# Will this change to a Trainium2 kernel pass its check?

The kernel runs 4 model parts in a row (deberta, fastc, griffin, zamba) on the 8 cores of one Trainium2 chip. It is written with Tile and Bass and kept as a source tree under src/, which a build step joins into one file. The check builds it, runs it in the instruction-level simulator with the race detector on, and compares the outputs with a reference. The source before the change passes.

## The change

~~~diff
--- a/src/common/sems.py
+++ b/src/common/sems.py
@@ -1,5 +1,5 @@
 from types import SimpleNamespace
-COUNTS = {"pe": 7, "act": 5, "dve": 7, "pool": 4}
+COUNTS = {"pe": 7, "act": 5, "dve": 8, "pool": 4}
 NORM = {"tallied": ("dve", 3), "rooted": ("pool", 0), "shifted": ("dve", 4), "centred_d": ("dve", 5), "centred_a": ("act", 3),
         "flipped": ("pe", 5), "fed_d": ("dve", 6), "fed_a": ("act", 4)}
 class Sems:
--- a/src/schedule.py
+++ b/src/schedule.py
@@ -117,46 +117,47 @@
 def zamba(g):
     z, sp = g.zamba, g.nc.sync
     g.nc.gpsimd.memset(z.raw[:, :, 0:3], 0.0)
-    with Exchange(g.tc, [*gr_sends.parts_outs(g, 0), *za_sends.enter_outs(g), *gr_sends.parts_outs(g, 1), gr_sends.y2(g, 0), *de_sends.rows_outs(g)]) as x:
+    outs = [*gr_sends.parts_outs(g, 0), *za_sends.enter_outs(g), *gr_sends.parts_outs(g, 1), gr_sends.y2(g, 0), *de_sends.rows_outs(g), gr_sends.y2(g, 1)]
+    with Exchange(g.tc, outs) as x:
         gr_mlp.wide(g, 0)
         gr_mlp.narrow(g, 0)
         gr_sends.parts(g, x, 0, 0)
         gr_mlp.wide(g, 1, za_load.Join(g, 31, range(0, 2), 1))
-        gr_mlp.narrow(g, 1, za_load.Join(g, 31, range(2, 4), 2))
         gr_mlp.add_up(g, 0)
         za_sends.features(g, x, 1)
         za_enter.squares(g, g.griffin.yt0)
         za_sends.squares(g, x, 2, z.sums)
         gr_mlp.by_rows(g, 0)
+        gr_mlp.narrow(g, 1, za_load.Join(g, 31, range(2, 4), 2))
         tables.fetch(g, ACT.Softplus)
+        za_load.finish_join(g, 31)
+        gr_sends.features(g, x, 0, 4)
         gr_sends.parts(g, x, 1, 3)
-        gr_sends.features(g, x, 0, 4)
         de_sends.rows(g, x, 5)
-    za_load.finish_join(g, 31)
-    za_load.join(g, 29)
-    stream.sent(g, 8.0)
-    za_close.residual(g)
-    stream.feed(g, 32, 33)
-    store(g, 2, slice(0, 256))
-    for i in range(2):
-        store(g, i, slice(0, 768))
-    za_enter.run(g, gr_mlp.Sum(g, 1, 3, 6, 3))
-    za_mix.run(g)
-    with Exchange(g.tc, [*za_sends.outs_outs(g), *za_sends.close_outs(g), gr_sends.y2(g, 1)]) as x:
+        stream.sent(g, 8.0)
+        za_close.residual(g)
+        stream.feed(g, 32, 33)
+        store(g, 2, slice(0, 256))
+        for i in range(2):
+            store(g, i, slice(0, 768))
+        za_enter.run(g, gr_mlp.Sum(g, 1, 3, 6, 3), za_load.Join(g, 29, range(4), 4, 6))
+        za_mix.run(g)
+        gr_mlp.by_rows(g, 1)
+        gr_sends.features(g, x, 1, 6)
+    with Exchange(g.tc, [*za_sends.outs_outs(g), *za_sends.close_outs(g)]) as x:
         za_close.project(g, 0)
         za_sends.outs(g, x, 0, 1)
         za_close.squares(g)
         za_sends.squares(g, x, 0, z.sums2)
         za_close.project(g, 1)
         za_sends.outs(g, x, 1, 2)
-        gr_mlp.by_rows(g, 1)
-        gr_sends.features(g, x, 1, 6)
         za_close.root(g)
         for n in range(3):
             za_close.finish(g, n)
             za_sends.columns(g, x, n, 3 + n)
-    store(g, 2, slice(256, 512))
-    for (q, cols, _), y in zip(za_close.PARTS, z.all_y):
+    for n, ((q, cols, _), y) in enumerate(zip(za_close.PARTS, z.all_y)):
         out = g.outs[3][q * 128 : (q + 1) * 128, :].rearrange("p (r c) -> p r c", r=8)
         sp.dma_start(out=out[:, :, cols], in_=y[:])
+        if n == 0:
+            store(g, 2, slice(256, 512))
 
--- a/src/zamba/enter.py
+++ b/src/zamba/enter.py
@@ -24,7 +24,7 @@
     dve.tensor_scalar(root, root, 1.0 / width, eps, ALU.mult, ALU.add).then_inc(added, 1)
     pool.wait_ge(added, 2)
     pool.tensor_tensor(root, root, g.c.root[:].to_broadcast([128, 2]), ALU.pow).then_inc(rooted, 1)
-def run(g, aside):
+def run(g, aside, join):
     nc, z, arena = g.nc, g.zamba, g.arena
     made, swept, spreads, timed, linked, turned = g.sem.pe[:6]
     curved, softened, faded = g.sem.act[:3]
@@ -48,7 +48,7 @@
         (faded, HEADS): [z.fade[:]],
         (turned, HEADS): [g.c.eye[:]],
         (valued, 2 * HEADS): [z.v[:], z.by[:], *arena.held(4, 5)],
-    } | aside.done()
+    } | aside.done() | join.done()
     with g.tc.tile_critical(name="za_in", done=done):
         clock.keep(g, 7, 8)
         for n in range(3):
@@ -63,7 +63,11 @@
             if n <= BLOCKS:
                 sweep(g, n - 1, swept, scaled, curved)
             if n + 3 <= BLOCKS + HEADS:
+                if n + 3 == BLOCKS + 1:
+                    nc.tensor.wait_ge(join.joined, 4)
                 make(g, n + 3, slots, made, scaled)
+            if 2 <= n <= 5:
+                join.chunk(n - 2)
             if n == 3:
                 steps(g, softened, stepped, timed)
             if n == 4:
--- a/src/zamba/load.py
+++ b/src/zamba/load.py
@@ -55,10 +55,11 @@
         dve.wait_ge(joined, 2)
         dve.tensor_tensor(z.w_dt[:], z.raw_dt[:, 0:K, :], z.raw_dt[:, K:, :], ALU.add).then_inc(joined, 1)
 class Join:
-    def __init__(self, g, n, chunks=range(4), first=0):
+    def __init__(self, g, n, chunks=range(4), on_act=0, on_dve=None):
         self.g, self.n, self.width, self.half = g, n, *((512, n - W_Z) if n < W_U else (U_COLS, n - W_U))
         self.chunks = chunks
-        self.scaled_b, (self.scaled_a, self.joined) = g.sem.act[first], g.sem.dve[first : first + 2]
+        first = on_act if on_dve is None else on_dve
+        self.scaled_b, (self.scaled_a, self.joined) = g.sem.act[on_act], g.sem.dve[first : first + 2]
     def chunk(self, i):
         nc, z, w, k = self.g.nc, self.g.zamba, stream.slot(self.g, self.n), self.chunks[i]
         part = lambda side: w[:, (side * 4 + k) * self.width : (side * 4 + k + 1) * self.width]
~~~

## Review

The diff passes a Join into run of src/zamba/enter.py and adds a wait on join.joined before one make. What does run put on each engine, and which semaphores and slots does it use?

~~~text
$ cat -n src/zamba/enter.py | sed -n '1,80p'
1	from concourse import mybir
2	from src.common import clock, stream
3	from src.zamba import links
4	from src.zamba.config import BLOCKS, EPS, GET, HEADS, IN, K, PUT, T, TAPS
5	from src.zamba.plan import U_COLS, W_U, W_Z
6	ACT, ALU, AXIS = mybir.ActivationFunctionType, mybir.AluOpType, mybir.AxisListType
7	ORDER = (PUT, GET, 0, 1, 2, 3)
8	def squares(g, yt):
9	    nc, z, bank = g.nc, g.zamba, g.arena.bank(4)[:, 0:2]
10	    squared, summed, filed = g.sem.act[0], g.sem.pe[0], g.sem.dve[0]
11	    done = {(squared, 1): [yt[:]], (summed, 1): [z.sq[:], z.ones[:]], (filed, 1): [z.sums[:], *g.arena.held(4)]}
12	    with g.tc.tile_critical(name="za_squares", done=done):
13	        nc.scalar.activation(z.sq[:], yt[:], ACT.Square).then_inc(squared, 1)
14	        nc.tensor.wait_ge(squared, 1)
15	        for q in range(2):
16	            last = nc.tensor.matmul(bank[:, q : q + 1], lhsT=z.sq[:, q * 128 : (q + 1) * 128], rhs=z.ones[:, 0:1], start=True, stop=True)
17	        last.then_inc(summed, 1)
18	        nc.vector.wait_ge(summed, 1)
19	        nc.vector.tensor_copy(z.sums[:], bank).then_inc(filed, 1)
20	def root_of(g, sums, root, width, eps, added, rooted):
21	    dve, pool = g.nc.vector, g.nc.gpsimd
22	    dve.tensor_reduce(root, sums.rearrange("p r q -> p q r"), AXIS.X, ALU.add).then_inc(added, 1)
23	    dve.wait_ge(added, 1)
24	    dve.tensor_scalar(root, root, 1.0 / width, eps, ALU.mult, ALU.add).then_inc(added, 1)
25	    pool.wait_ge(added, 2)
26	    pool.tensor_tensor(root, root, g.c.root[:].to_broadcast([128, 2]), ALU.pow).then_inc(rooted, 1)
27	def run(g, aside):
28	    nc, z, arena = g.nc, g.zamba, g.arena
29	    made, swept, spreads, timed, linked, turned = g.sem.pe[:6]
30	    curved, softened, faded = g.sem.act[:3]
31	    added, scaled, stepped, masked, gapped, valued = g.sem.dve[:6]
32	    rooted = g.sem.pool[0]
33	    slots = [stream.slot(g, n) for n in (W_U, W_U + 1, W_Z, W_Z + 1)]
34	    done = {
35	        (made, 1 + BLOCKS + HEADS): [z.h[:], z.w_dt[:], *(s[:] for s in slots)],
36	        (swept, BLOCKS): [z.raw[:], z.taps[:]],
37	        (spreads, 3): [z.ones[:], g.c.ones[:], z.sel[:], z.dt[:]],
38	        (curved, BLOCKS + 1): [z.u[:], z.gate[:]],
39	        (softened, 1): [z.rate[:]],
40	        (added, 5): [z.all_sums[:], z.root[:], z.diag[:]],
41	        (rooted, 1): [g.c.root[:]],
42	        (scaled, 1 + BLOCKS + HEADS): [z.scale[:], z.gate[:], *arena.held(0)],
43	        (timed, 1): [g.c.eye32[:]],
44	        (stepped, 3): [z.step[:], z.one[:]],
45	        (linked, 1): [],
46	        (masked, 3): [z.link[:], z.tri[:], *arena.held(2)],
47	        (gapped, 2 * HEADS): arena.held(6, 7),
48	        (faded, HEADS): [z.fade[:]],
49	        (turned, HEADS): [g.c.eye[:]],
50	        (valued, 2 * HEADS): [z.v[:], z.by[:], *arena.held(4, 5)],
51	    } | aside.done()
52	    with g.tc.tile_critical(name="za_in", done=done):
53	        clock.keep(g, 7, 8)
54	        for n in range(3):
55	            make(g, n, slots, made, scaled)
56	        scales(g, added, rooted, spreads)
57	        make(g, 3, slots, made, scaled)
58	        take(g, 0, made, scaled)
59	        nc.scalar.wait_ge(scaled, 1)
60	        nc.scalar.activation(z.dt[:, 0, :], z.dt[:, 0, :], ACT.Softplus, bias=z.rate[:, 0:1]).then_inc(softened, 1)
61	        for n in range(1, 1 + BLOCKS + HEADS):
62	            take(g, n, made, scaled)
63	            if n <= BLOCKS:
64	                sweep(g, n - 1, swept, scaled, curved)
65	            if n + 3 <= BLOCKS + HEADS:
66	                make(g, n + 3, slots, made, scaled)
67	            if n == 3:
68	                steps(g, softened, stepped, timed)
69	            if n == 4:
70	                links.links(g, curved, linked)
71	            if n == 6:
72	                by_position(g, timed, stepped)
73	                links.spread(g, stepped, spreads)
74	            if n == 7:
75	                links.mask(g, linked, masked)
76	            if n >= 8:
77	                links.gaps(g, n - 8, spreads, gapped)
78	                links.fade(g, n - 8, gapped, faded)
79	            if n >= 9:
80	                links.values(g, n - 9, curved, turned, valued)
~~~

run uses sem.dve[:6], sem.act[:3] and sem.pe[:6]; the new Join takes dve 6 and 7 and act 4. Those lines did not show what make reads. From the call at line 66: which slot does make(n + 3) read?

~~~text
$ cat -n src/zamba/enter.py | sed -n '80,159p'
80	                links.values(g, n - 9, curved, turned, valued)
81	        nc.tensor.wait_ge(masked, 3)
82	        aside.add()
83	        links.gaps(g, HEADS - 1, spreads, gapped)
84	        links.fade(g, HEADS - 1, gapped, faded)
85	        for h in range(HEADS):
86	            links.weigh_values(g, h, turned, valued)
87	            if h >= 2:
88	                continue
89	            links.values(g, h + 2, curved, turned, valued)
90	        nc.scalar.wait_ge(scaled, 1 + BLOCKS + HEADS)
91	        nc.scalar.activation(z.gate[:], z.gate[:], ACT.Silu).then_inc(curved, 1)
92	        aside.file()
93	def bank_of(g, n):
94	    return g.arena.bank((n - 1) % 3)[:, 0:T] if n else g.arena.bank(3)[0:HEADS, 0:T]
95	def make(g, n, slots, made, scaled):
96	    pe, z = g.nc.tensor, g.zamba
97	    if n >= 4:
98	        pe.wait_ge(scaled, n - 2)
99	    for k in range(K):
100	        if n == 0:
101	            w = z.w_dt[:, k, :]
102	        elif n <= BLOCKS:
103	            at = k % 4 * U_COLS + ORDER[n - 1] * 128
104	            w = slots[k // 4][:, at : at + 128]
105	        else:
106	            at = k % 4 * 512 + (n - 1 - BLOCKS) * 128
107	            w = slots[2 + k // 4][:, at : at + 128]
108	        last = pe.matmul(bank_of(g, n), lhsT=w, rhs=z.h[:, k, :], start=k == 0, stop=k == K - 1)
109	    last.then_inc(made, 1)
110	def take(g, n, made, scaled):
111	    dve, z = g.nc.vector, g.zamba
112	    scale = z.scale[:] if n else z.scale[0:HEADS, :]
113	    if n == 0:
114	        out = z.dt[:, 0, :]
115	    elif n <= BLOCKS:
116	        out = z.raw[:, ORDER[n - 1], 3:]
117	    else:
118	        out = z.gate[:, n - 1 - BLOCKS, :]
119	    dve.wait_ge(made, n + 1)
120	    dve.tensor_tensor(out, bank_of(g, n), scale, ALU.mult).then_inc(scaled, 1)
121	def scales(g, added, rooted, spreads):
122	    nc, z, bank = g.nc, g.zamba, g.arena.bank(6)[:, 0:T]
123	    root_of(g, z.all_sums[:], z.root[:], IN, EPS, added, rooted)
124	    nc.vector.wait_ge(rooted, 1)
125	    for q in range(2):
126	        nc.vector.tensor_scalar(z.diag[:, q, :], g.c.eye32[:], z.root[:, q : q + 1], None, ALU.mult).then_inc(added, 1)
127	    nc.tensor.wait_ge(added, 4)
128	    for q in range(2):
129	        last = nc.tensor.matmul(bank[:, q * 128 : (q + 1) * 128], lhsT=z.ones[:], rhs=z.diag[:, q, :], start=True, stop=True)
130	    last.then_inc(spreads, 1)
131	    nc.vector.wait_ge(spreads, 1)
132	    nc.vector.tensor_copy(z.scale[:], bank).then_inc(added, 1)
133	    nc.vector.wait_ge(added, 5)
134	def sweep(g, n, swept, scaled, curved):
135	    nc, z, b = g.nc, g.zamba, ORDER[n]
136	    out = g.arena.bank(4 + n % 2)[:, 0:T]
137	    nc.tensor.wait_ge(scaled, n + 2)
138	    if n >= 2:
139	        nc.tensor.wait_ge(curved, n - 1)
140	    for j in range(TAPS):
141	        last = nc.tensor.matmul(out, lhsT=z.taps[:, b, j, :], rhs=z.raw[:, b, j : j + T], start=j == 0, stop=j == TAPS - 1)
142	    last.then_inc(swept, 1)
143	    nc.scalar.wait_ge(swept, n + 1)
144	    nc.scalar.activation(z.u[:, b, :], out, ACT.Silu).then_inc(curved, 1)
145	def steps(g, softened, stepped, timed):
146	    nc, z, bank = g.nc, g.zamba, g.arena.bank(7)
147	    nc.vector.wait_ge(softened, 1)
148	    nc.vector.tensor_scalar(z.step[:], z.dt[:, 0, :], z.rate[:, 1:2], None, ALU.mult).then_inc(stepped, 1)
149	    nc.vector.wait_ge(stepped, 1)
150	    nc.vector.tensor_tensor_scan(z.dt[:, 1, :], z.one[:], z.step[:], 0.0, ALU.mult, ALU.add).then_inc(stepped, 1)
151	    nc.tensor.wait_ge(stepped, 2)
152	    for i in range(2):
153	        for q in range(2):
154	            at = (i * 2 + q) * HEADS
155	            last = nc.tensor.transpose(bank[:, at : at + HEADS], z.dt[:, i, q * 128 : (q + 1) * 128], g.c.eye32[0:HEADS, 0:HEADS])
156	    last.then_inc(timed, 1)
157	def by_position(g, timed, stepped):
158	    dve, z = g.nc.vector, g.zamba
159	    dve.wait_ge(timed, 1)
~~~

The first part of run showed slots handed to make. From the diff's hunk on class Join: what does chunk issue, on which engines, with which waits, and what does done promise for the slots?

~~~text
$ cat -n src/zamba/load.py | sed -n '1,80p'
1	import concourse.bass as bass
2	import numpy as np
3	from concourse import mybir
4	from src.common import stream, vectors
5	from src.common.arena import P
6	from src.common.stream import rows
7	from src.zamba.config import BLOCKS, GET, HEADS, K, PUT, TAPS, V
8	from src.zamba.plan import G_A, G_O, NCOLS, TAP, U_COLS, W_U, W_Z
9	ACT, ALU = mybir.ActivationFunctionType, mybir.AluOpType
10	def run(g):
11	    z, pid = g.zamba, g.c.pid
12	    w = lambda n: g.ins["zamba_" + n]
13	    items = [(z.rows[at : at + k, :], w(n)[:].rearrange("(k p) -> k p", p=P)) for at, n, k in ((G_A, "g_a", 2 * K), (G_O, "g_o", HEADS))]
14	    val = w("taps")[:, bass.ds(pid * 512, 512)].rearrange("j (b p) -> b j p", p=P)
15	    items += [(z.rows[TAP + 4 * b : TAP + 4 * b + TAPS, :], val[b]) for b in range(HEADS)]
16	    for e, b in enumerate((PUT, GET)):
17	        items += [(z.rows[TAP + 4 * b : TAP + 4 * b + TAPS, :], w("taps")[:, bass.ds(pid // 4 * P + (V + 256 * e), P)])]
18	    items += [(z.skip[:], w("skip")[:].unsqueeze(0).partition_broadcast(P))]
19	    items += [(z.head[:, i : i + 1], w(n)[:].unsqueeze(1)) for i, n in enumerate(("dt_bias", "a_log"))]
20	    items += [(z.tri[:], g.nc.inline_tensor(np.triu(np.ones((P, P), np.float32)), name="tri_c")[:, :])]
21	    items += [(z.raw_dt[:], rows(w("w_dt"), 0, 2 * K))]
22	    stream.bring(g, "za_small", g.sem.small[3], g.nc.sync, items)
23	def prepare(g):
24	    nc, z = g.nc, g.zamba
25	    dve, act = nc.vector, nc.scalar
26	    turned, raised = g.sem.pe[0], g.sem.act[0]
27	    listed, tapped, rated, joined = g.sem.dve[:4]
28	    cleared = g.sem.pool[0]
29	    done = {
30	        (turned, 1): [z.rows[:], g.c.eye[:]],
31	        (listed, 1): [z.cols[:], *g.arena.held(6)],
32	        (raised, 1): [],
33	        (tapped, BLOCKS * TAPS): [z.taps[:]],
34	        (rated, 3): [z.rate[:], z.head[:], z.sel[:], g.c.eye32[:]],
35	        (joined, 3): [z.raw_dt[:], z.w_dt[:], z.cols[:]],
36	        (cleared, 2): [z.ones[:], z.one[:]],
37	    }
38	    with g.tc.tile_critical(name="za_prepare", done=done):
39	        for t in (z.ones, z.one):
40	            nc.gpsimd.memset(t[:], 1.0).then_inc(cleared, 1)
41	        vectors.turn(g, z.rows, z.cols, NCOLS, 6, (turned, 1), listed)
42	        act.activation(z.rate[:, 1:2], z.head[:, 1:2], ACT.Exp).then_inc(raised, 1)
43	        dve.tensor_copy(z.rate[:, 0:1], z.head[:, 0:1]).then_inc(rated, 1)
44	        dve.tensor_copy(z.sel[:], g.c.eye32[0:HEADS, 0:HEADS].unsqueeze(2).to_broadcast([HEADS, HEADS, P])).then_inc(rated, 1)
45	        dve.wait_ge(raised, 1)
46	        dve.tensor_scalar(z.rate[:, 1:2], z.rate[:, 1:2], -1.0, None, ALU.mult).then_inc(rated, 1)
47	        dve.wait_ge(listed, 1)
48	        for b in range(BLOCKS):
49	            for j in range(TAPS):
50	                at = TAP + 4 * b + j
51	                dve.tensor_scalar(z.taps[:, b, j, :], g.c.eye[:], z.cols[:, at : at + 1], None, ALU.mult).then_inc(tapped, 1)
52	        for i in range(2):
53	            gain = z.cols[:, G_A + i * K : G_A + (i + 1) * K].unsqueeze(2).to_broadcast([P, K, HEADS])
54	            dve.tensor_tensor(z.raw_dt[:, i * K : (i + 1) * K, :], z.raw_dt[:, i * K : (i + 1) * K, :], gain, ALU.mult).then_inc(joined, 1)
55	        dve.wait_ge(joined, 2)
56	        dve.tensor_tensor(z.w_dt[:], z.raw_dt[:, 0:K, :], z.raw_dt[:, K:, :], ALU.add).then_inc(joined, 1)
57	class Join:
58	    def __init__(self, g, n, chunks=range(4), first=0):
59	        self.g, self.n, self.width, self.half = g, n, *((512, n - W_Z) if n < W_U else (U_COLS, n - W_U))
60	        self.chunks = chunks
61	        self.scaled_b, (self.scaled_a, self.joined) = g.sem.act[first], g.sem.dve[first : first + 2]
62	    def chunk(self, i):
63	        nc, z, w, k = self.g.nc, self.g.zamba, stream.slot(self.g, self.n), self.chunks[i]
64	        part = lambda side: w[:, (side * 4 + k) * self.width : (side * 4 + k + 1) * self.width]
65	        gain = lambda side: z.cols[:, G_A + side * K + 4 * self.half + k : G_A + side * K + 4 * self.half + k + 1]
66	        nc.scalar.activation(part(1), part(1), ACT.Copy, scale=gain(1)).then_inc(self.scaled_b, 1)
67	        nc.vector.tensor_scalar(part(0), part(0), gain(0), None, ALU.mult).then_inc(self.scaled_a, 1)
68	        nc.vector.wait_ge(self.scaled_a, i + 1)
69	        nc.vector.wait_ge(self.scaled_b, i + 1)
70	        nc.vector.tensor_tensor(part(0), part(0), part(1), ALU.add).then_inc(self.joined, 1)
71	    def done(self):
72	        count = len(self.chunks)
73	        return {(self.scaled_a, count): [], (self.scaled_b, count): [], (self.joined, count): [stream.slot(self.g, self.n)[:], self.g.zamba.cols[:]]}
74	def join(g, n):
75	    j = Join(g, n)
76	    with g.tc.tile_critical(name=f"za_join{n}", done=j.done()):
77	        for i in range(4):
78	            j.chunk(i)
79	    if n >= W_U:
80	        finish_join(g, n)
~~~

make(7) reads slots[2] and slots[3] if BLOCKS is 6. Its new joined wait precedes chunk(3), whose ACT half stands behind the wait for sweep(4) at line 143 of enter.py: hazard one, a cycle. Hazard two: Join and Sum(g, 1, 3, 6, 3) may share a counter. What are BLOCKS, W_Z and W_U?

~~~text
$ grep -rnE 'BLOCKS.*=|HEADS.*=|TAPS.*=|W_U.*=|W_Z.*=|U_COLS.*=|PUT.*=|Join\(|finish_join|^def slot' src
src/griffin/config.py:12:TAPS = 4
src/griffin/plan.py:8:W_U, W_Y, W_GATE, W_O, W_MLP, W_DOWN = 19, 21, 23, 24, 26, 27
src/deberta/config.py:1:T, D, HEADS, E, F = 768, 768, 12, 64, 3072
src/deberta/plan.py:9:W_QKV, W_O, W_UP, W_DOWN = 0, 1, 2, 5
src/deberta/plan.py:54:        out[W_UP + i] = [(at, cols(w("up"), 1024 * i + at, run), 0, 1024) for at in range(0, 1024, run)]
src/deberta/load.py:43:def slots(g):
src/schedule.py:124:        gr_mlp.wide(g, 1, za_load.Join(g, 31, range(0, 2), 1))
src/schedule.py:125:        gr_mlp.narrow(g, 1, za_load.Join(g, 31, range(2, 4), 2))
src/schedule.py:135:    za_load.finish_join(g, 31)
src/common/stream.py:21:def slot(g, n):
src/fastc/config.py:1:T, D, HEADS, E, F = 768, 512, 8, 64, 2048
src/fastc/config.py:3:TAPS, REACH = 9, 4
src/fastc/load.py:13:    items += [(f.rows[TAP : TAP + TAPS * KC, :], w("taps")[:, :].rearrange("j (k p) -> (j k) p", p=P))]
src/zamba/config.py:1:T, D, V, HEADS = 256, 2048, 4096, 4
src/zamba/config.py:4:BLOCKS = HEADS + 2
src/zamba/config.py:5:PUT, GET = HEADS, HEADS + 1
src/zamba/config.py:6:TAPS = 4
src/zamba/plan.py:6:U_COLS = 1024
src/zamba/plan.py:8:W_Z, W_U, W_O = 28, 30, 32
src/zamba/plan.py:69:        out[W_Z + h] = [(i * 4 * 512, rows(w("z"), i * K + 4 * h, i * K + 4 * h + 4)) for i in range(2)]
src/zamba/plan.py:70:        out[W_U + h] = []
src/zamba/plan.py:74:            out[W_U + h] += [(first, part[:, :, bass.ds(pid * 512, 512)], 0, U_COLS), (first + 512, part[:, :, V:], 0, U_COLS)]
src/zamba/load.py:75:    j = Join(g, n)
src/zamba/load.py:80:        finish_join(g, n)
src/zamba/load.py:81:def finish_join(g, n):
src/zamba/load.py:83:    cols = w[:, 0 : 4 * U_COLS].rearrange("p (k n) -> p k n", k=4)
~~~

That a cycle exists depends on the block count and on the counters being distinct. From gr_mlp.Sum in the diff: at which lines is the class defined, and where are the counters of Sems and the weight slots of stream set?

~~~text
$ grep -rnE 'class Sum|class Sems|class Exchange|def (by_rows|add_up|narrow|wide|feed|sent|slot|bring|clear)\b|^import.*mlp|import mlp|tile_critical\(' src
src/griffin/recur.py:28:    with g.tc.tile_critical(name="gr_recur", done=done):
src/griffin/mlp.py:7:def wide(g, h, aside=None):
src/griffin/mlp.py:16:    with g.tc.tile_critical(name=f"gr_wide{h}", done=done):
src/griffin/mlp.py:38:def narrow(g, h, aside=None):
src/griffin/mlp.py:47:    with g.tc.tile_critical(name=f"gr_narrow{h}", done=done):
src/griffin/mlp.py:70:class Sum:
src/griffin/mlp.py:87:def add_up(g, h):
src/griffin/mlp.py:89:    with g.tc.tile_critical(name=f"gr_sum{h}", done=s.done()):
src/griffin/mlp.py:92:def by_rows(g, h):
src/griffin/mlp.py:98:    with g.tc.tile_critical(name=f"gr_by_rows{h}", done=done):
src/griffin/rows.py:34:    with g.tc.tile_critical(name="gr_rows", done=done):
src/griffin/rows.py:66:def add_up(g, outs, w, summed):
src/griffin/enter.py:23:    with g.tc.tile_critical(name="gr_scale", done=done):
src/griffin/enter.py:62:    with g.tc.tile_critical(name="gr_in", done=done):
src/griffin/enter.py:82:    with g.tc.tile_critical(name="gr_split", done=done):
src/griffin/load.py:7:def clear(g):
src/griffin/load.py:36:    with g.tc.tile_critical(name="gr_prepare", done=done):
src/griffin/load.py:73:    with g.tc.tile_critical(name="gr_pack", done={(packed, 4): [r.w_gate[:], r.w_gate_tail[:], w[:]]}):
src/deberta/mix.py:27:    with g.tc.tile_critical(name="de_mix", done=done):
src/deberta/mix.py:34:def wide(g, picked, spread_a, spread_d):
src/deberta/mix.py:45:def add_up(g, outs, summed, picked, spread_a, spread_d):
src/deberta/project.py:28:    with g.tc.tile_critical(name="de_project", done=done):
src/deberta/ffn.py:26:    with g.tc.tile_critical(name="de_ffn", done=done):
src/deberta/attend.py:30:    with g.tc.tile_critical(name="de_attend", done=done):
src/common/stream.py:21:def slot(g, n):
src/common/stream.py:23:def feed(g, first, last, calm=0):
src/common/stream.py:28:def sent(g, us):
src/common/stream.py:30:    with g.tc.tile_critical(name="sent", done={(issued, 1): []}):
src/common/stream.py:39:    with g.tc.tile_critical(name=f"load{n}", done={(landed, 16 * len(pieces)): [tensor[:]]}):
src/common/stream.py:55:def bring(g, name, sem, queue, items):
src/common/stream.py:57:    with g.tc.tile_critical(name=name, done=done):
src/common/exchange.py:2:class Exchange:
src/common/sems.py:5:class Sems:
src/fastc/close.py:15:    with g.tc.tile_critical(name="fc_close", done=done):
src/fastc/project.py:28:    with g.tc.tile_critical(name="fc_project", done=done):
src/fastc/project.py:49:def wide(g):
src/fastc/project.py:55:    with g.tc.tile_critical(name="fc_wide", done=done):
src/fastc/conv.py:32:    with g.tc.tile_critical(name="fc_conv", done=done):
src/fastc/attend.py:25:    with g.tc.tile_critical(name="fc_attend", done=done):
src/fastc/load.py:34:    with g.tc.tile_critical(name="fc_prepare", done=done):
(53 lines in all)
~~~

BLOCKS is HEADS + 2 = 6, W_Z is 28 and W_U is 30, so slot 29 is slots[3] and make(7) is the first make of the else branch. From class Sum at line 70: which counters does it take?

~~~text
$ cat -n src/griffin/mlp.py | sed -n '38,112p'
38	def narrow(g, h, aside=None):
39	    nc, r, arena = g.nc, g.griffin, g.arena
40	    summed, moved, kept = g.sem.pe[1], g.sem.act[1], g.sem.dve[1]
41	    w, hid, part = stream.slot(g, W_DOWN), *((r.hid0, r.part0), (r.hid1, r.part1))[h]
42	    done = {
43	        (summed, KD): [hid[:], w[:]],
44	        (moved, KD // 2): [part[:], *arena.held(4, 6)],
45	        (kept, KD // 2): [part[:], *arena.held(5, 7)],
46	    } | (aside.done() if aside else {})
47	    with g.tc.tile_critical(name=f"gr_narrow{h}", done=done):
48	        for j in range(KD):
49	            out = arena.bank(4 + j % 4)[:, 0:HALF]
50	            engine, copy, sem = (nc.vector, nc.vector.tensor_copy, kept) if j % 2 else (nc.scalar, nc.scalar.copy, moved)
51	            if j >= 4:
52	                nc.tensor.wait_ge(sem, (j - 4) // 2 + 1)
53	            for f in range(KF):
54	                last = nc.tensor.matmul(out, lhsT=w[:, f * D + j * 128 : f * D + j * 128 + 128], rhs=hid[:, f, :], start=f == 0, stop=f == KF - 1)
55	            last.then_inc(summed, 1)
56	            engine.wait_ge(summed, j + 1)
57	            copy(part[:, j, :], out).then_inc(sem, 1)
58	        for i in range(len(aside.chunks) if aside else 0):
59	            aside.chunk(i)
60	def widen(g, h, f, pieces, made):
61	    pe, r, w = g.nc.tensor, g.griffin, stream.slot(g, W_MLP)
62	    for i in range(2):
63	        for piece in pieces:
64	            for k in ROW_PIECES[piece]:
65	                at, place = (i * KD + k) * 384 + f * 128, (k - ROW_PIECES[piece][0]) * OWN
66	                rows = r.normed[piece][:, 4 * h : 4 * h + 4, place : place + OWN]
67	                last = pe.matmul(sum_of(g, h, f, i), lhsT=w[:, at : at + 128], rhs=rows, start=k == 0, stop=k == KD - 1)
68	        if pieces[-1] == len(ROW_PIECES) - 1:
69	            last.then_inc(made, 1)
70	class Sum:
71	    def __init__(self, g, h, bank=0, on_pe=0, on_act=0):
72	        r = g.griffin
73	        self.g, self.h, self.bank, self.summed, self.filed = g, h, bank, g.sem.pe[on_pe], g.sem.act[on_act]
74	        self.parts, self.yt = ((r.parts0, r.yt0), (r.parts1, r.yt1))[h]
75	        self.total = g.arena.bank(bank)[:, 0:HALF]
76	    def add(self):
77	        pe, eye = self.g.nc.tensor, self.g.c.eye[:]
78	        pe.matmul(self.total, lhsT=eye, rhs=self.g.griffin.xts[:, 4 * self.h : 4 * self.h + 4, :], start=True, stop=False)
79	        for c in range(8):
80	            last = pe.matmul(self.total, lhsT=eye, rhs=self.parts[:, c, :], start=False, stop=c == 7)
81	        last.then_inc(self.summed, 1)
82	    def file(self):
83	        self.g.nc.scalar.wait_ge(self.summed, 1)
84	        self.g.nc.scalar.copy(self.yt[:], self.total).then_inc(self.filed, 1)
85	    def done(self):
86	        return {(self.summed, 1): [self.parts[:], self.g.griffin.xts[:], self.g.c.eye[:]], (self.filed, 1): [self.yt[:], *self.g.arena.held(self.bank)]}
87	def add_up(g, h):
88	    s = Sum(g, h)
89	    with g.tc.tile_critical(name=f"gr_sum{h}", done=s.done()):
90	        s.add()
91	        s.file()
92	def by_rows(g, h):
93	    nc, r, arena = g.nc, g.griffin, g.arena
94	    turned, written = g.sem.pe[1], g.sem.act[1]
95	    bank = arena.bank(2, BF16)[:, 0:HALF].rearrange("p (q d) -> p q d", q=2)
96	    yt, y = ((r.yt0, r.y0), (r.yt1, r.y1))[h]
97	    done = {(turned, 1): [yt[:], g.c.eye[:]], (written, 1): [y[:], *arena.held(2)]}
98	    with g.tc.tile_critical(name=f"gr_by_rows{h}", done=done):
99	        for q in range(2):
100	            last = nc.tensor.transpose(bank[:, q, :], yt[:, q * 128 : (q + 1) * 128], g.c.eye[:])
101	        last.then_inc(turned, 1)
102	        nc.scalar.wait_ge(turned, 1)
103	        nc.scalar.copy(y[:], bank).then_inc(written, 1)
~~~

The list did not show how counters are laid out. From class Sems at line 5: are act 4, dve 6 and dve 7 separate counters after COUNTS changes?

~~~text
$ cat -n src/common/sems.py | sed -n '1,40p'
1	from types import SimpleNamespace
2	COUNTS = {"pe": 7, "act": 5, "dve": 7, "pool": 4}
3	NORM = {"tallied": ("dve", 3), "rooted": ("pool", 0), "shifted": ("dve", 4), "centred_d": ("dve", 5), "centred_a": ("act", 3),
4	        "flipped": ("pe", 5), "fed_d": ("dve", 6), "fed_a": ("act", 4)}
5	class Sems:
6	    def __init__(self, tc):
7	        for engine, count in COUNTS.items():
8	            setattr(self, engine, [tc.alloc_semaphore(f"{engine}{i}") for i in range(count)])
9	        self.small = [tc.alloc_semaphore(f"small{i}") for i in range(7)]
10	        self.norm = SimpleNamespace(**{name: getattr(self, engine)[i] for name, (engine, i) in NORM.items()})
~~~

BLOCKS = 6 was shown, but not the exchange. From the diff's longer Exchange block around za_enter.run: what do entering and leaving it do?

~~~text
$ cat -n src/common/exchange.py | sed -n '1,70p'
1	GROUP = [list(range(8))]
2	class Exchange:
3	    def __init__(self, tc, outs):
4	        self.outs, self.context = outs, tc.collective(replica_groups=GROUP, shared_outs=list(outs), sems=len(outs))
5	    def __enter__(self):
6	        self.cc = self.context.__enter__()
7	        return self
8	    def __exit__(self, *error):
9	        return self.context.__exit__(*error)
10	    def scatter(self, i, src, pattern, view=None):
11	        self._send(i, src, view, rearrange=pattern)
12	    def gather(self, i, src, pattern, view=None):
13	        self._send(i, src, view, repeat=pattern)
14	    def _send(self, i, src, view, **pattern):
15	        out = self.outs[i] if view is None else view
16	        inc = self.cc.remote_dma_broadcast_einops(out, src, remote_sem=self.cc.sems[i], **pattern)
17	        self.cc.wait_inc(self.cc.sems[i], inc, acquire=[self.outs[i]])
~~~

Line 70 of enter.py calls links.links at n = 4, between chunk(2) and chunk(3). The lines read did not show its waits. From that call: which engine waits and increments does src/zamba/links.py hold?

~~~text
$ grep -rnE 'def |wait_ge|then_inc' src/zamba/links.py
5:def links(g, curved, linked):
9:    pe.wait_ge(curved, 2)
11:    pe.matmul(bank[:, T:], lhsT=put[:, 128:], rhs=get[:, 128:], start=True, stop=True).then_inc(linked, 1)
12:def mask(g, linked, masked):
15:    nc.vector.wait_ge(linked, 1)
17:        nc.vector.tensor_tensor(z.link[:, cols], bank[:, cols], z.tri[:], ALU.mult).then_inc(masked, 1)
18:    nc.vector.tensor_copy(z.link[:, 128:T], bank[:, 128:T]).then_inc(masked, 1)
19:def spread(g, stepped, spreads):
21:    pe.wait_ge(stepped, 3)
25:            last.then_inc(spreads, 1)
26:def gaps(g, h, spreads, gapped):
29:    dve.wait_ge(spreads, 2 + h // 2)
31:        dve.tensor_scalar(z.fade[:, h, to], src, z.by[:, 1, q, h : h + 1], 0.0, ALU.subtract, ALU.min).then_inc(gapped, 1)
32:def fade(g, h, gapped, faded):
34:    act.wait_ge(gapped, 2 * h + 2)
35:    act.activation(z.fade[:, h, :], z.fade[:, h, :], ACT.Exp).then_inc(faded, 1)
36:def values(g, h, curved, turned, valued):
39:    nc.tensor.wait_ge(curved, HEADS + 2)
41:        nc.tensor.wait_ge(valued, 2 * (h - 1))
44:    last.then_inc(turned, 1)
45:def weigh_values(g, h, turned, valued):
48:    nc.vector.wait_ge(turned, h + 1)
50:        nc.vector.tensor_scalar(z.v[:, h, q, :], bank[:, q, :], z.by[:, 0, q, h : h + 1], None, ALU.mult).then_inc(valued, 1)
~~~

Sum holds pe 6 and act 3, links.links only makes the PE wait for curved 2, and act 4, dve 6 and dve 7 are distinct; Exchange passes sems=len(outs) to tc.collective. Does the Tile code keep each engine's program order inside tile_critical, and how does it treat a semaphore shortage or deadlock?

~~~text
$ grep -rnE 'def (tile_critical|alloc_semaphore|collective)|program order|in order|[Dd]eadlock|[Oo]ut of semaphores|reorder' docs
(library or docs, not printed)
~~~

The previous pages may not show the code side. From tc.collective in exchange.py line 4 and tile_critical in run: where in lib/concourse are these defined, so that program order and semaphore limits can be checked?

~~~text
$ grep -rnE 'def (tile_critical|alloc_semaphore|collective)\b|[Dd]eadlock|[Nn]o free semaphore|[Rr]an out of sem' lib/concourse
(library or docs, not printed)
~~~

The docs hits in 01-tensor-engine.md line 200 give ACT and DVE strict queue order, and line 405 the same for matmuls; the shortage hit in bass2jax.py decided nothing for this kernel. tile_critical is at line 849 of tile_rust.pyi: does its description let waits inside it move, and what does it say of order?

~~~text
$ cat -n lib/concourse/tile_rust.pyi | sed -n '849,925p'
(library or docs, not printed)
~~~

The stub gives the signature of tile_critical with its done map and says nothing of order, so program order inside it rests on the docs' strict engine queues and is likely. A cycle runs between PE, ACT and DVE at n = 4 and n = 5 of run. Does the check stop on that cycle?

## Verdict

1. The change moves the join of slot 29 into run of enter.py: chunk(0) to chunk(3) at n = 2 to 5. BLOCKS = 6, so PE waits for joined 4 before make(7), at n = 4.
2. Before, za_load.join(g, 29) finished in its own critical section (load.py 74-78), which named the slot's tile in done. Now that one wait guards it.
3. Semaphores in run: Join takes act 4, dve 6 and dve 7; run takes act 0-2 and dve 0-5; Sum takes pe 6 and act 3. They do not collide inside this section.
4. PE at n = 4: sweep(3), then the wait for joined 4. The matmuls of sweep(4), issued at n = 5, stand behind it.
5. ACT at n = 5: sweep(4) issues wait_ge(swept, 5) (line 143) and its Silu; the ACT copy of chunk(3) comes after. swept reaches 5 only with sweep(4) on PE.
6. DVE: chunk(3) waits for scaled_b 4 (load.py 69), the increment of that ACT copy, before it raises joined to 4. take(5) needs made 6, from make(5) at n = 2, so it is no obstacle.
7. Cycle: PE waits for DVE, DVE for ACT, ACT for PE. The docs give ACT and DVE strict queues; that tile_critical keeps the written order is likely.
8. Still open: the longer Exchange, the moved narrow and store, finish_join, arena placement, and the semaphore total. The cycle weighs most.

Forecast: deadlock.

## The check

~~~text
tile_stack_deberta_fastc_griffin_zamba.py: 48 modules, 2627 lines
E   concourse.bass_interp.DeadlockException: Deadlock detected!
Core 3 deadlocked waiting for Sem114 (dve1), sem=125 is_ge 131 in I-6988
Core 3 deadlocked waiting for Sem120 (dve7), sem=3 is_ge 4 in I-3904
Core 3 deadlocked waiting for Sem102 (pe1), sem=71 is_ge 72 in I-3930
Core 3 deadlocked waiting for Sem112 (act4), sem=17 is_ge 18 in I-3944
Core 3 deadlocked waiting for Sem162 (DMAHOSTGEN0_88), sem=128 is_ge 160 in I-7085
(cores stuck: [0, 1, 2, 3, 4, 5, 6, 7]; every core's waits and its program are in check.log)
1 failed
~~~

## Finding the cause

The run stopped on that cycle: joined (dve7) stands at 3 of 4, and ACT, DVE and PE wait on each other. Does issuing the four chunks one step earlier, so that chunk(3) no longer stands behind sweep(4), let the kernel finish with right outputs?

The run, not the build, deadlocks on semaphores: dve7 (joined) is 3 and a waiter needs 4, pe1 (swept) is 71 and needs 72, act4 (scaled_b) is 17 and needs 18. In run of src/zamba/enter.py the added PE wait for joined 4 comes at n = 4, before make(7), while the added condition 2 <= n <= 5 issues chunk(3) at n = 5. Before that chunk's ACT copy, sweep(4) has put wait_ge(swept, 5) on ACT, and its matmuls on PE stand behind the joined wait. DVE waits in chunk(3) for scaled_b, so joined never reaches 4. The line that set it off is the chunk window, which ends one step after the wait that needs it. The dve1 and DMA waits in the message are likely consequences.

~~~diff
--- a/src/zamba/enter.py
+++ b/src/zamba/enter.py
@@ -66,8 +66,8 @@
                 if n + 3 == BLOCKS + 1:
                     nc.tensor.wait_ge(join.joined, 4)
                 make(g, n + 3, slots, made, scaled)
-            if 2 <= n <= 5:
-                join.chunk(n - 2)
+            if 1 <= n <= 4:
+                join.chunk(n - 1)
             if n == 3:
                 steps(g, softened, stepped, timed)
             if n == 4:
~~~

The kernel likely passes. At n = 4 the ACT copy of chunk(3) stands behind the Silu of sweep(3), whose matmuls PE issues before its joined wait, and DVE needs made 5 from make(4) at n = 1. The longer Exchange remains unproven.

~~~text
tile_stack_deberta_fastc_griffin_zamba.py: 48 modules, 2627 lines
Relative error of output 0 in the simulator: 3.128e-03
Relative error of output 1 in the simulator: 4.646e-03
Relative error of output 2 in the simulator: 7.547e-03
Relative error of output 3 in the simulator: 8.779e-03
1 passed
~~~

## Why

In `run` of src/zamba/enter.py, the change put the PE wait for `joined` 4 at n = 4, ahead of `make(7)`, but issued `chunk(3)` at n = 5. There its ACT copy stood behind the wait for `swept` 5 from `sweep(4)`, whose matmuls stood on PE behind the `joined` wait. DVE waited for that copy before raising `joined`. The run deadlocked with dve7 at 3 of 4, pe1 at 71 of 72 and act4 at 17 of 18. With the chunks at n = 1 to 4, the kernel passed; that edit moved all four, so the runs do not isolate `chunk(3)`.

In the failing order, `sweep(4)` was written ahead of the last chunk of slot 29; in the source before the change and in the passing version, all four chunks were written ahead of `sweep(4)`.

Read before the verdict: src/zamba/enter.py:1-80, src/zamba/enter.py:80-159, src/zamba/load.py:1-80, src/griffin/mlp.py:38-112, src/common/sems.py:1-40, src/common/exchange.py:1-70, lib/concourse/tile_rust.pyi:849-925.
